# Will this change to a Trainium2 kernel pass its check?

The kernel runs 3 model parts in a row (unet, rnnt, qwen05) on the 8 cores of one Trainium2 chip. It is written with Tile and Bass and kept as a source tree under src/, which a build step joins into one file. The check builds it, runs it in the instruction-level simulator with the race detector on, and compares the outputs with a reference. The source before the change passes.

## The change

~~~diff
--- a/src/common/exchange.py
+++ b/src/common/exchange.py
@@ -1,12 +1,14 @@
+from src.common.order import behind
 from src.common.shapes import CORES
 ALL = [list(range(CORES))]
-def gather(k, dst, src, pattern, stream="main", **sizes):
-    _send(k, dst, src, stream, sizes, repeat=pattern)
+def gather(k, dst, src, pattern, stream="main", after=None, **sizes):
+    _send(k, dst, src, stream, sizes, after, repeat=pattern)
 def scatter(k, dst, src, pattern, stream="main", **sizes):
-    _send(k, dst, src, stream, sizes, rearrange=pattern)
-def _send(k, dst, src, stream, sizes, **word):
+    _send(k, dst, src, stream, sizes, None, rearrange=pattern)
+def _send(k, dst, src, stream, sizes, after, **word):
     with k.tc.collective(replica_groups=ALL, shared_outs=[dst], sems=1, stream=stream) as cc:
         (recv,) = cc.sems
         inc = cc.remote_dma_broadcast_einops(dst, src, remote_sem=recv, sizes=sizes or None, **word)
+        behind(k, cc.last_trigger.ins, after)
         cc.wait_inc(recv, inc, acquire=[dst])
 
--- a/src/common/output.py
+++ b/src/common/output.py
@@ -1,5 +1,4 @@
 from src.common.exchange import gather
-from src.common.order import queued
 from src.common.shapes import BF16, CORES, P, RUN
 class Rows:
     def __init__(self, k, n, part, own, ch):
@@ -11,12 +10,11 @@
         for t in range(tiles):
             k.nc.tensor.transpose(ps[:, t, :], y[:, t, :], k.consts.ident[:])
         k.nc.vector.tensor_copy(self.rows[:], ps[:].rearrange("p t c -> p (t c)"))
-    def send(self):
+    def send(self, after=None):
         self.every = self.k.nc.dram_tensor(self.name, [self.own // RUN, CORES, RUN, self.ch], BF16)
-        gather(self.k, self.every[:, :, :, :], self.rows[:], "R (i s) c -> S i R s c", stream="rows", s=RUN)
-    def store(self, engine, after=None):
+        gather(self.k, self.every[:, :, :, :], self.rows[:], "R (i s) c -> S i R s c", stream="rows", after=after, s=RUN)
+    def store(self, engine):
         first = self.own * CORES * int(self.part or 0)
         out = self.k.outs[self.n][first : first + self.own * CORES, :].rearrange("(i r s) c -> i r s c", r=CORES, s=RUN)
-        dma = engine.dma_start(out=out, in_=self.every[:, :, :, :])
-        queued(self.k, dma.ins, after)
+        engine.dma_start(out=out, in_=self.every[:, :, :, :])
 
--- a/src/qwen/attention.py
+++ b/src/qwen/attention.py
@@ -18,14 +18,14 @@
         self.mix, self.p, self.tot, self.pt = k.sb(f"q_mix{h}", [P, PER, OWN], BF16), {}, {}, {}
     def scores(self, i, g):
         k, nc, h, part = self.k, self.k.nc, self.h, slice(g * D, g * D + D)
-        w, ps = h * EACH + i, k.ps("qs_ps", [ROWS, WINDOWS, CORES, RUN], bank=4 + g)
+        w, ps = h * EACH + i, k.ps("qs_ps", [ROWS, WINDOWS, CORES, RUN], bank=4 - 2 * i + g)
         heads = self.q[part, i].rearrange("p m s -> p (m s)")
         for b in range(h + 1):
             n = EACH if b < h else i + 1
             nc.tensor.matmul(ps[:, b * EACH : b * EACH + n], lhsT=heads, rhs=self.keys[b][part, :n], start=b == 0, stop=False, skip_group_check=True)
         nc.tensor.matmul(ps[:, w], lhsT=self.spread, rhs=self.mask, start=False, stop=True, skip_group_check=True)
-        self.p[i, g] = k.sb(f"qp{g}", [ROWS, WINDOWS * P], BF16)
-        self.tot[i, g] = exponents(k, "qw", ps[:, : w + 1].rearrange("q i r s -> q (i r s)"), self.p[i, g][:, : (w + 1) * P], g)
+        self.p[i, g] = k.sb(f"qp{h}{i}{g}", [ROWS, WINDOWS * P], BF16)
+        self.tot[i, g] = exponents(k, "qw", ps[:, : w + 1].rearrange("q i r s -> q (i r s)"), self.p[i, g][:, : (w + 1) * P], f"{i}{g}")
     def turned(self, i, g):
         k = self.k
         k.nc.vector.reciprocal(out=self.tot[i, g][:], in_=self.tot[i, g][:])
@@ -46,11 +46,14 @@
         for i in range(EACH):
             for g in range(GROUPS):
                 self.scores(i, g)
-            yield
+        yield
+        for i in range(EACH):
+            if i:
+                self.mixed(i - 1)
             for g in range(GROUPS):
                 self.turned(i, g)
             yield
-            self.mixed(i)
+        self.mixed(EACH - 1)
         yield
 def add_attention(k, l, h, x, mix, name):
     nc, out = k.nc, k.sb(name, [P, TILES, OWN], F32)
--- a/src/qwen/feed.py
+++ b/src/qwen/feed.py
@@ -3,11 +3,11 @@
 from src.common.norm import over_rows, over_tiles
 from src.common.shapes import ACT, ALU, BF16, CORES, F32, P
 from src.qwen.config import OWN, TILES, TOKENS, UNIT_TILES
-from src.qwen.project import row_factor
+from src.qwen.project import row_factor, squares_summed
 def spread_rows(k, l, h, x, vec):
     nc, xg, out = k.nc, k.sb(f"q_xg{h}", [P, TILES, OWN], F32), k.sb(f"q_h{h}", [P, TILES, OWN], BF16)
     nc.gpsimd.tensor_tensor(out=xg[:], in0=x[:], in1=over_rows(vec["g_m", l], OWN), op=ALU.mult)
-    factor = row_factor(k, h, x, bank=5)
+    factor = row_factor(k, h, squares_summed(k, h, x, bank=5))
     nc.vector.tensor_tensor(out=out[:], in0=xg[:], in1=over_tiles(factor[:], TILES), op=ALU.mult)
     every = k.sb(f"h_all{h}", [P, CORES, TILES * OWN], BF16)
     gather(k, every[:], out[:].rearrange("p t n -> p (t n)"), "R p f -> S p R f", stream=f"rows_of_{h}")
@@ -26,7 +26,7 @@
         nc.vector.tensor_tensor(out=hid[:size, m, :], in0=gate[:size], in1=flat[:, 1], op=ALU.mult)
         if m == 0:
             k.stream.window(f"units{l}{h}", mm)
-        yield
+        yield mm
 def shares(k, l, h, hid):
     nc, w = k.nc, k.stream[f"qwen_down{l}"]
     part = k.sb(f"part{h}", [P, CORES, TILES * OWN], BF16)
--- a/src/qwen/layer.py
+++ b/src/qwen/layer.py
@@ -7,7 +7,7 @@
 from src.qwen.rows import first_rows, result
 class Qwen:
     def __init__(self, k, pid):
-        self.k, self.x, self.queries, self.every, self.sent, self.parts = k, [None] * HALVES, {}, {}, {}, {}
+        self.k, self.x, self.queries, self.every, self.sent, self.parts, self.first = k, [None] * HALVES, {}, {}, {}, {}, {}
         self.tables = load.Tables(k, pid)
         self.keys, self.values = ([[None] * HALVES for _ in range(LAYERS)] for _ in range(2))
     def prepare(self):
@@ -16,7 +16,9 @@
     def begin(self, h, y1):
         self.x[h] = first_rows(self.k, h, y1)
     def project(self, l, h):
-        self.queries[h], self.every[h] = project_half(self.k, l, h, self.x[h], self.vec, self.tables)
+        if l:
+            self.settle(h)
+        self.queries[h], self.every[h] = yield from project_half(self.k, l, h, self.x[h], self.vec, self.tables)
     def attend(self, l, h):
         k, q, every = self.k, self.queries[h], self.every[h]
         self.keys[l][h], self.values[l][h], first = every, *value_tiles(k, h, every)
@@ -27,9 +29,14 @@
         yield
         self.sent[h] = spread_rows(k, l, h, self.x[h], self.vec)
         yield
+    def side(self, l, h):
+        yield from self.project(l, h)
+        yield from self.attend(l, h)
     def feed(self, l, h):
         hid = self.k.sb(f"hid{h}", [P, len(UNIT_TILES), TOKENS], BF16)
-        yield from units(self.k, l, h, self.sent[h], hid)
+        for mm in units(self.k, l, h, self.sent[h], hid):
+            self.first.setdefault(f"units{l}{h}", mm)
+            yield
         self.parts[h] = yield from shares(self.k, l, h, hid)
     def settle(self, h):
         self.x[h] = add_shares(self.k, h, self.x[h], self.parts[h], f"q_xa{h}")
--- a/src/qwen/plan.py
+++ b/src/qwen/plan.py
@@ -6,11 +6,13 @@
     ITEMS += [(f"{name}{h}", size) for name, size in (
         ("q_xa", 896), ("q_xb", 896), ("q_xg", 896), ("q_sq", 448), ("q_v", 128), ("q_y", 128), ("q_t", 128), ("q_h", 448),
         ("kv_t", 256), ("kv_b", 128), ("k_cos", 128), ("k_sin", 128), ("kv_send", 128), ("kv_all", 1024), ("v_keys", 512),
-        ("q_q", 448), ("q_mix", 448), ("q_pair", 256), ("h_all", 3584), ("hid", 2560), ("qp", 1024), ("qpt", 896), ("qw_max", 32), ("qw_sum", 32), ("gate", 1024), ("rows1", 1280))]
+        ("q_q", 448), ("q_mix", 448), ("q_pair", 256), ("h_all", 3584), ("hid", 2560), ("qp", 1024), ("qpt", 896), ("qw_max0", 32), ("qw_sum0", 32), ("qw_max1", 32), ("qw_sum1", 32), ("gate", 1024), ("rows1", 1280))]
 ITEMS += [("q_f", 896), ("q_b", 448), ("q_cos", 896), ("q_sin", 896)]
 PLAN = lay(*SHARED, [(f"{name}{h}", 3584) for h in range(2) for name in ("part", "parts")]) | lay(*REST, ITEMS)
 for h in range(2):
     PLAN[f"q_out{h}"] = PLAN[f"q_h{h}"]
     PLAN[f"rows2{h}"] = PLAN[f"h_all{h}"]
     PLAN[f"v_flat{h}"] = PLAN[f"q_xg{h}"]
+    for g in range(2):
+        PLAN[f"qp{h}0{g}"], PLAN[f"qp{h}1{g}"] = PLAN[f"qp{g}"], PLAN[f"hid{h}"] + 1024 * g
 
--- a/src/qwen/project.py
+++ b/src/qwen/project.py
@@ -3,13 +3,14 @@
 from src.common.norm import column_sums, over_rows, over_tiles, rsqrt
 from src.common.shapes import ACT, ALU, BF16, CORES, D, F32, P
 from src.qwen.config import CH, EACH, EPS, OWN, PER, RUN, TILES
-def row_factor(k, h, x, bank):
-    nc, sq = k.nc, k.sb(f"q_sq{h}", [P, TILES, OWN], BF16)
-    nc.scalar.activation(out=sq[:], in_=x[:], func=ACT.Square)
-    tot = column_sums(k, "rms_ps", sq, bank)
+def squares_summed(k, h, x, bank):
+    sq = k.sb(f"q_sq{h}", [P, TILES, OWN], BF16)
+    k.nc.scalar.activation(out=sq[:], in_=x[:], func=ACT.Square)
+    return column_sums(k, "rms_ps", sq, bank)
+def row_factor(k, h, tot):
     v, y, t = (k.sb(f"{n}{h}", [P, OWN], F32) for n in ("q_v", "q_y", "q_t"))
-    nc.vector.tensor_scalar(out=v[:], in0=tot[:], scalar1=1.0 / CH, scalar2=EPS, op0=ALU.mult, op1=ALU.add)
-    rsqrt(nc, y[:], v[:], t[:])
+    k.nc.vector.tensor_scalar(out=v[:], in0=tot[:], scalar1=1.0 / CH, scalar2=EPS, op0=ALU.mult, op1=ALU.add)
+    rsqrt(k.nc, y[:], v[:], t[:])
     return y
 def rotate(k, names, x, trig, rot, ps, out, like):
     nc, n = k.nc, x.shape[1]
@@ -18,15 +19,12 @@
     nc.gpsimd.tensor_tensor(out=a[:], in0=x, in1=over_tiles(trig[:, 0], n), op=ALU.mult)
     nc.vector.tensor_tensor(out=b[:], in0=ps, in1=over_tiles(trig[:, 1], n), op=ALU.mult)
     nc.vector.tensor_tensor(out=out, in0=like(a[:]), in1=like(b[:]), op=ALU.add)
-def keys_values(k, l, h, xg, factor, vec, trig, rot):
+def keys_values(k, l, h, ps, factor, vec, trig, rot):
     nc = k.nc
-    ps = k.ps("kv_ps", [P, 2, OWN], bank=5)
-    for n, name in enumerate("kv"):
-        project(nc, ps[:, n, :], k.stream[f"qwen_{name}{l}"], 0, xg)
     t, b, send = k.sb(f"kv_t{h}", [P, 2, OWN], F32), k.sb(f"kv_b{h}", [P, 1, OWN], BF16), k.sb(f"kv_send{h}", [P, 2, OWN], BF16)
     nc.vector.tensor_tensor(out=t[:], in0=ps[:], in1=over_tiles(factor[:], 2), op=ALU.mult)
     nc.vector.tensor_scalar(out=b[:, 0, :], in0=t[:, 0, :], scalar1=vec["b_k", l], scalar2=None, op0=ALU.add)
-    nc.vector.tensor_scalar(out=send[:, 1, :], in0=t[:, 1, :], scalar1=vec["b_v", l], scalar2=None, op0=ALU.add)
+    nc.scalar.activation(out=send[:, 1, :], in_=t[:, 1, :], func=ACT.Identity, bias=vec["b_v", l], scale=1.0)
     rot_ps = k.ps("krot_ps", [P, 1, OWN], bank=6)
     rotate(k, (f"k_cos{h}", f"k_sin{h}"), b[:], trig[:, 0:2], rot, rot_ps[:], send[:, 0:1, :], lambda v: v)
     every = k.sb(f"kv_all{h}", [P, CORES, 2 * OWN], BF16)
@@ -38,12 +36,9 @@
         n = tiles.stop - tiles.start
         k.nc.vector.tensor_tensor(out=f[out, odd : 7 : 2, :], in0=ps[src, tiles, :], in1=over_tiles(factor[src, :], n), op=ALU.mult)
     return f
-def queries(k, l, h, xg, factor, vec, trig, rot):
-    nc, ps = k.nc, k.ps("q_ps", [P, TILES, OWN], bank=7)
-    for m in range(TILES):
-        project(nc, ps[:, m, :], k.stream[f"qwen_q{l}"], m, xg)
+def queries(k, l, h, ps, factor, vec, trig, rot):
     f, b, q = pair_heads(k, ps, factor), k.sb("q_b", [P, PER, OWN], BF16), k.sb(f"q_q{h}", [P, EACH, PER, RUN], BF16)
-    nc.vector.tensor_tensor(out=b[:], in0=f[:], in1=over_rows(vec["b_q", l], OWN), op=ALU.add)
+    k.nc.vector.tensor_tensor(out=b[:], in0=f[:], in1=over_rows(vec["b_q", l], OWN), op=ALU.add)
     rot_ps = k.ps("qrot_ps", [P, PER, OWN], bank=6)
     rotate(k, ("q_cos", "q_sin"), b[:], trig[:, 2:4], rot, rot_ps[:], q[:].rearrange("p i m s -> p m i s"),
            lambda v: v.rearrange("p m (i s) -> p m i s", i=EACH))
@@ -51,8 +46,18 @@
 def project_half(k, l, h, x, vec, tables):
     xg = k.sb(f"q_xg{h}", [P, TILES, OWN], BF16)
     k.nc.vector.tensor_tensor(out=xg[:], in0=x[:], in1=over_rows(vec["g_a", l], OWN), op=ALU.mult)
-    factor = row_factor(k, h, x, bank=7)
+    kv_ps, q_ps = k.ps("kv_ps", [P, 2, OWN], bank=5), k.ps("q_ps", [P, TILES, OWN], bank=7)
+    for n, name in enumerate("kv"):
+        project(k.nc, kv_ps[:, n, :], k.stream[f"qwen_{name}{l}"], 0, xg)
+    tot = squares_summed(k, h, x, bank=6)
+    for m in range(TILES):
+        project(k.nc, q_ps[:, m, :], k.stream[f"qwen_q{l}"], m, xg)
+    factor = row_factor(k, h, tot)
+    yield
     trig = tables.trig[:, :, h * OWN : (h + 1) * OWN]
-    every = keys_values(k, l, h, xg, factor, vec, trig, tables.rot)
-    return queries(k, l, h, xg, factor, vec, trig, tables.rot), every
+    every = keys_values(k, l, h, kv_ps, factor, vec, trig, tables.rot)
+    yield
+    q = queries(k, l, h, q_ps, factor, vec, trig, tables.rot)
+    yield
+    return q, every
 
--- a/src/schedule.py
+++ b/src/schedule.py
@@ -10,6 +10,7 @@
 from src.unet.load import loads as unet_loads
 from src.windows import WINDOWS
 A, B = 0, 1
+WOVEN = "sm sm sm smm sm sm sm sm s"
 def run(k):
     pid = k.nc.partition_id()
     k.stream = Stream(k, unet_loads(k.ins) + rnnt_loads(k.ins) + qwen_loads(k.ins), WINDOWS)
@@ -28,29 +29,22 @@
         rows0.send()
         through(rnnt.finish(A))
         qwen.begin(A, rnnt.y1[A])
-        qwen.project(0, A)
+        through(qwen.project(0, A))
         rnnt.steps(2, 4)
         weave(qwen.attend(0, A), rnnt.finish(B), "ms ms ms ms mmm")
         qwen.begin(B, rnnt.y1[B])
-        qwen.project(0, B)
         rows0.store(k.nc.sync)
-        weave(qwen.feed(0, A), qwen.attend(0, B), "mmm s m s m s m s m s")
+        weave(qwen.feed(0, A), qwen.side(0, B), WOVEN)
         for rows in rnnt.rows:
-            rows.send()
-        qwen.settle(A)
-        qwen.project(1, A)
-        weave(qwen.feed(0, B), qwen.attend(1, A), "mm s m s m s m s m s m s")
+            rows.send(after=qwen.first["units00"])
+        weave(qwen.feed(0, B), qwen.side(1, A), WOVEN)
         for rows in rnnt.rows:
             rows.store(k.nc.sync)
-        qwen.settle(B)
-        qwen.project(1, B)
-        weave(qwen.feed(1, A), qwen.attend(1, B), "mmm s m s m s m s m s")
+        weave(qwen.feed(1, A), qwen.side(1, B), WOVEN)
         qwen.settle(A)
         ends = [qwen.result(A)]
-        chain = qwen.feed(1, B)
-        next(chain)
-        ends[0].send()
-        through(chain)
+        through(qwen.feed(1, B))
+        ends[0].send(after=qwen.first["units11"])
         ends[0].store(k.nc.sync)
         qwen.settle(B)
         ends.append(qwen.result(B))
~~~

## Review

The diff moves score tiles to banks 4 - 2 * i + g, gives qp{h}1{g} tiles bytes of hid, delays sends by an after argument, and reorders projections. This listing is to show which files src holds, so that memory placement, banks and order helpers can be located.

~~~text
$ wc -l src/*
    1 src/NAME
  206 src/build.py
   23 src/common/arena.py
    8 src/common/batch.py
   18 src/common/consts.py
   11 src/common/exchange.py
   52 src/common/groupnorm.py
   11 src/common/kernel.py
    6 src/common/matmul.py
   19 src/common/norm.py
   17 src/common/order.py
   21 src/common/output.py
   28 src/common/section.py
   13 src/common/shapes.py
   14 src/common/softmax.py
   40 src/common/stream.py
   24 src/common/vectors.py
   13 src/common/warm.py
   10 src/common/weave.py
   18 src/main.py
   61 src/qwen/attention.py
   12 src/qwen/config.py
   52 src/qwen/feed.py
   37 src/qwen/layer.py
   59 src/qwen/load.py
   15 src/qwen/plan.py
   57 src/qwen/project.py
   14 src/qwen/rows.py
    9 src/rnnt/config.py
   26 src/rnnt/layer.py
   17 src/rnnt/load.py
   51 src/rnnt/mlp.py
    8 src/rnnt/plan.py
   79 src/rnnt/steps.py
   58 src/schedule.py
   45 src/unet/attention.py
    8 src/unet/config.py
   33 src/unet/layer.py
   25 src/unet/load.py
   12 src/unet/output.py
   11 src/unet/plan.py
   44 src/unet/qkv.py
   68 src/unet/resnet.py
   10 src/windows.py
 1364 total
~~~

The listing showed 44 files, with src/common/arena.py, order.py and src/qwen/plan.py as small files that likely decide placement and order. What does each line of order.py contain for order?

~~~text
$ grep -rnE . src/common/order.py
1:from contextlib import contextmanager
2:from concourse import mybir
3:SYNC = mybir.DependencyInfo(mybir.DependencyClass.Sync, mybir.DependencyReason.DATA)
4:QUEUE = mybir.DependencyInfo(mybir.DependencyClass.NoSync, mybir.DependencyReason.SCHED_ONLY)
5:def behind(k, ins, other):
6:    if other is not None:
7:        k.tc.add_manual_dep(ins, other.ins.name, SYNC, reason="held back")
8:def queued(k, ins, other):
9:    if other is not None and not k.by_hand:
10:        k.tc.add_manual_dep(ins, other.ins.name, QUEUE, reason="queued")
11:@contextmanager
12:def by_hand(k):
13:    e = mybir.EngineType
14:    with k.tc.manual_schedule(engines={e.PE, e.Activation, e.DVE, e.SP}):
15:        k.by_hand = True
16:        yield
17:        k.by_hand = False
~~~

Order.py line 14 puts PE, Activation, DVE and SP under a manual schedule. How does src/qwen/attention.py allocate score banks, qp, qpt and mix, and which instructions use them?

~~~text
$ cat -n src/qwen/attention.py | sed -n '1,61p'
1	from src.common.matmul import accumulate, project
2	from src.common.shapes import ALU, BF16, CORES, D, F32, P
3	from src.common.softmax import divided, exponents, turn
4	from src.qwen.config import EACH, GROUPS, OWN, PER, ROWS, RUN, TILES, WINDOWS
5	def value_tiles(k, h, every):
6	    nc, ps = k.nc, k.ps("vt_ps", [P, EACH, P], bank=6, dtype=BF16)
7	    flat, out = k.sb(f"v_flat{h}", [P, EACH, CORES, RUN], BF16), k.sb(f"v_keys{h}", [P, EACH, P], BF16)
8	    first = nc.gpsimd.tensor_copy(flat[:], every[:, :, 1, :].rearrange("p r (i s) -> p i r s", i=EACH))
9	    for i in range(EACH):
10	        nc.tensor.transpose(ps[:, i, :], flat[:, i].rearrange("p r s -> p (r s)"), k.consts.ident[:])
11	    nc.vector.tensor_copy(out[:], ps[:])
12	    return out, first
13	class Attention:
14	    def __init__(self, k, h, q, keys, values, tables):
15	        self.k, self.h, self.q, self.values = k, h, q, values
16	        self.keys = [every[:, :, 0, :].rearrange("p r (i s) -> p i r s", s=RUN) for every in keys]
17	        self.spread, self.mask = tables.spread[:].rearrange("s m t -> s (m t)"), tables.mask[:].rearrange("s (r t) -> s r t", r=CORES)
18	        self.mix, self.p, self.tot, self.pt = k.sb(f"q_mix{h}", [P, PER, OWN], BF16), {}, {}, {}
19	    def scores(self, i, g):
20	        k, nc, h, part = self.k, self.k.nc, self.h, slice(g * D, g * D + D)
21	        w, ps = h * EACH + i, k.ps("qs_ps", [ROWS, WINDOWS, CORES, RUN], bank=4 + g)
22	        heads = self.q[part, i].rearrange("p m s -> p (m s)")
23	        for b in range(h + 1):
24	            n = EACH if b < h else i + 1
25	            nc.tensor.matmul(ps[:, b * EACH : b * EACH + n], lhsT=heads, rhs=self.keys[b][part, :n], start=b == 0, stop=False, skip_group_check=True)
26	        nc.tensor.matmul(ps[:, w], lhsT=self.spread, rhs=self.mask, start=False, stop=True, skip_group_check=True)
27	        self.p[i, g] = k.sb(f"qp{g}", [ROWS, WINDOWS * P], BF16)
28	        self.tot[i, g] = exponents(k, "qw", ps[:, : w + 1].rearrange("q i r s -> q (i r s)"), self.p[i, g][:, : (w + 1) * P], g)
29	    def turned(self, i, g):
30	        k = self.k
31	        k.nc.vector.reciprocal(out=self.tot[i, g][:], in_=self.tot[i, g][:])
32	        self.pt[i, g] = k.sb(f"qpt{g}", [P, WINDOWS, ROWS], BF16)
33	        turn(k, self.p.pop((i, g)), self.h * EACH + i + 1, k.ps("qpt_ps", [P, WINDOWS, ROWS], bank=6, dtype=BF16), self.pt[i, g],
34	             k.nc.vector.tensor_copy if g else k.nc.scalar.copy)
35	    def mixed(self, i):
36	        k, w = self.k, self.h * EACH + i
37	        ps, pair = k.ps("qmix_ps", [ROWS, GROUPS, D], bank=7), k.sb(f"q_pair{self.h}", [ROWS, GROUPS, D], BF16)
38	        for g in range(GROUPS):
39	            accumulate(k.nc, ps[:, g, :], ((self.pt[i, g][:, j, :], self.values[j // EACH][:, j % EACH, g * D : g * D + D]) for j in range(w + 1)))
40	        for g in range(GROUPS):
41	            divided(k, pair[:, g, :], ps[:, g, :], self.tot[i, g][:])
42	        back = k.ps("qback_ps", [P, ROWS], bank=7, dtype=BF16)
43	        k.nc.tensor.transpose(back[:], pair[:].rearrange("q g d -> q (g d)"), k.consts.ident[:ROWS, :ROWS])
44	        self.last = k.nc.scalar.copy(self.mix[:, :, i * RUN : (i + 1) * RUN], back[:].rearrange("p (m s) -> p m s", m=PER))
45	    def run(self):
46	        for i in range(EACH):
47	            for g in range(GROUPS):
48	                self.scores(i, g)
49	            yield
50	            for g in range(GROUPS):
51	                self.turned(i, g)
52	            yield
53	            self.mixed(i)
54	        yield
55	def add_attention(k, l, h, x, mix, name):
56	    nc, out = k.nc, k.sb(name, [P, TILES, OWN], F32)
57	    ps = k.ps("qo_ps", [P, TILES, OWN], bank=4)
58	    for m in range(TILES):
59	        project(nc, ps[:, m, :], k.stream[f"qwen_o{l}"], m, mix)
60	    nc.vector.tensor_tensor(out=out[:], in0=ps[:], in1=x[:], op=ALU.add)
61	    return out
~~~

Attention.py line 21 puts scores on banks 4 and 5 before the change, with qpt_ps on 6, qmix_ps on 7 and qo_ps on 4; the change adds banks 2 and 3 for i equal to 1. Which banks and tiles do units and shares in src/qwen/feed.py use, and with which instructions?

~~~text
$ cat -n src/qwen/feed.py | sed -n '1,52p'
1	from src.common.exchange import gather, scatter
2	from src.common.matmul import accumulate
3	from src.common.norm import over_rows, over_tiles
4	from src.common.shapes import ACT, ALU, BF16, CORES, F32, P
5	from src.qwen.config import OWN, TILES, TOKENS, UNIT_TILES
6	from src.qwen.project import row_factor
7	def spread_rows(k, l, h, x, vec):
8	    nc, xg, out = k.nc, k.sb(f"q_xg{h}", [P, TILES, OWN], F32), k.sb(f"q_h{h}", [P, TILES, OWN], BF16)
9	    nc.gpsimd.tensor_tensor(out=xg[:], in0=x[:], in1=over_rows(vec["g_m", l], OWN), op=ALU.mult)
10	    factor = row_factor(k, h, x, bank=5)
11	    nc.vector.tensor_tensor(out=out[:], in0=xg[:], in1=over_tiles(factor[:], TILES), op=ALU.mult)
12	    every = k.sb(f"h_all{h}", [P, CORES, TILES * OWN], BF16)
13	    gather(k, every[:], out[:].rearrange("p t n -> p (t n)"), "R p f -> S p R f", stream=f"rows_of_{h}")
14	    return every
15	def units(k, l, h, every, hid):
16	    nc, rows = k.nc, every[:].rearrange("p r (t n) -> p t r n", t=TILES)
17	    for m, size in enumerate(UNIT_TILES):
18	        ps = k.ps("unit_ps", [P, 2, CORES, OWN], bank=m % 2)
19	        for n, name in enumerate(("gate", "up")):
20	            w = k.stream[f"qwen_{name}{l}"]
21	            mm = accumulate(nc, ps[:size, n], ((w[:, t, m * P : m * P + size], rows[:, t]) for t in range(TILES)))
22	        gate = k.sb(f"gate{m % 2}", [P, TOKENS], F32)
23	        flat = ps[:size].rearrange("p n r t -> p n (r t)")
24	        nc.scalar.activation(out=gate[:size], in_=flat[:, 0], func=ACT.Tanh, scale=0.5)
25	        nc.vector.scalar_tensor_tensor(out=gate[:size], in0=gate[:size], scalar=1.0, in1=flat[:, 0], op0=ALU.add, op1=ALU.mult)
26	        nc.vector.tensor_tensor(out=hid[:size, m, :], in0=gate[:size], in1=flat[:, 1], op=ALU.mult)
27	        if m == 0:
28	            k.stream.window(f"units{l}{h}", mm)
29	        yield
30	def shares(k, l, h, hid):
31	    nc, w = k.nc, k.stream[f"qwen_down{l}"]
32	    part = k.sb(f"part{h}", [P, CORES, TILES * OWN], BF16)
33	    by_tile = part[:].rearrange("p r (t n) -> p t r n", t=TILES)
34	    for a in range(0, TILES, 2):
35	        b = min(a + 2, TILES)
36	        ps = k.ps("wd_ps", [P, 2, CORES, OWN], bank=2 + a // 2 % 2)
37	        for m in range(a, b):
38	            accumulate(nc, ps[:, m - a], ((w[:size, t, m * P : (m + 1) * P], hid[:size, t].rearrange("p (r n) -> p r n", r=CORES))
39	                                          for t, size in enumerate(UNIT_TILES)))
40	        (nc.scalar.copy if a // 2 % 2 else nc.vector.tensor_copy)(by_tile[:, a:b], ps[:, : b - a])
41	        if b < TILES:
42	            yield
43	    parts = k.sb(f"parts{h}", [P, CORES, TILES * OWN], BF16)
44	    scatter(k, parts[:], part[:], "R p S f -> S p R f", stream=f"parts{h}")
45	    yield
46	    return parts
47	def add_shares(k, h, x, parts, name):
48	    nc, tot = k.nc, k.ps("tot_ps", [P, TILES * OWN], bank=6)
49	    accumulate(nc, tot[:], ((k.consts.half[:], parts[:, r, :]) for r in range(CORES)))
50	    out = k.sb(name, [P, TILES, OWN], F32)
51	    nc.vector.tensor_tensor(out=out[:], in0=tot[:].rearrange("p (t n) -> p t n", t=TILES), in1=x[:], op=ALU.add)
52	    return out
~~~

Feed.py line 18 puts unit_ps on banks 0 and 1 and line 36 puts wd_ps on banks 2 and 3, the same banks that score tiles of i equal to 1 now take. How does the arena allocate banks and SBUF tiles?

~~~text
$ cat -n src/common/arena.py | sed -n '1,23p'
1	from src.common.shapes import F32, P, nbytes
2	RING = 0, 154368
3	KEEP = 154368, 158528
4	ACTS = 158528, 212480
5	BANK = 2048
6	def lay(start, end, items):
7	    out, at = {}, start
8	    for name, size in items:
9	        out[name], at = at, at + (size + 31) // 32 * 32
10	    assert at <= end, f"plan needs {at - end} bytes more"
11	    return out
12	class Arena:
13	    def __init__(self, sbuf, psum, plan):
14	        self.sbuf, self.psum, self.plan = sbuf, psum, plan
15	    def sb(self, name, shape, dtype=F32, at=None):
16	        at = self.plan[name] if at is None else at
17	        return self.sbuf.tile(list(shape), dtype, name=name, tag=name, offset=at)
18	    def ps(self, name, shape, bank, dtype=F32):
19	        cols = 1
20	        for n in shape[1:]:
21	            cols *= n
22	        assert shape[0] <= P and bank * BANK + cols * nbytes(dtype) <= 8 * BANK, name
23	        return self.psum.tile(list(shape), dtype, name=name, tag=f"{name}{bank}", offset=bank * BANK)
~~~

Arena.py lines 15 to 23 place sb tiles by plan or offset and ps tiles at bank * BANK with a tag of name and bank. The change edits the ITEMS and the PLAN of src/qwen/plan.py and places qp{h}1{g} at hid offsets. What does the whole of plan.py place, in which order, and between which bounds?

~~~text
$ grep -rnE . src/qwen/plan.py
1:from src.common.arena import ACTS, lay
2:SHARED = ACTS[0], ACTS[0] + 14976
3:REST = SHARED[1], ACTS[1]
4:ITEMS = []
5:for h in range(2):
6:    ITEMS += [(f"{name}{h}", size) for name, size in (
7:        ("q_xa", 896), ("q_xb", 896), ("q_xg", 896), ("q_sq", 448), ("q_v", 128), ("q_y", 128), ("q_t", 128), ("q_h", 448),
8:        ("kv_t", 256), ("kv_b", 128), ("k_cos", 128), ("k_sin", 128), ("kv_send", 128), ("kv_all", 1024), ("v_keys", 512),
9:        ("q_q", 448), ("q_mix", 448), ("q_pair", 256), ("h_all", 3584), ("hid", 2560), ("qp", 1024), ("qpt", 896), ("qw_max", 32), ("qw_sum", 32), ("gate", 1024), ("rows1", 1280))]
10:ITEMS += [("q_f", 896), ("q_b", 448), ("q_cos", 896), ("q_sin", 896)]
11:PLAN = lay(*SHARED, [(f"{name}{h}", 3584) for h in range(2) for name in ("part", "parts")]) | lay(*REST, ITEMS)
12:for h in range(2):
13:    PLAN[f"q_out{h}"] = PLAN[f"q_h{h}"]
14:    PLAN[f"rows2{h}"] = PLAN[f"h_all{h}"]
15:    PLAN[f"v_flat{h}"] = PLAN[f"q_xg{h}"]
~~~

Do the pages of docs say how tiles placed at an offset wait for other tiles on the same bytes, and where do they speak of sends?

~~~text
$ grep -rnE 'offset=|at the same (bytes|offset|place)|placed|shared_outs|last_trigger|stream=|wait_inc' docs
(library or docs, not printed)
~~~

The grep pointed to docs/trainium-docs/programming-models/02-tile.md line 48 for overlapping offsets, line 87 for other cores' writes and line 329 for where a wait_inc is traced. What are the rules on overlapping tiles: which later use of an older tile is refused, and when is a wait added?

~~~text
$ cat -n docs/trainium-docs/programming-models/02-tile.md | sed -n '46,96p'
(library or docs, not printed)
~~~

02-tile.md line 48 says a first write waits for the last use of tiles written earlier on those bytes; line 62 has the compile end in a deadlock where a single instruction reads a tile and writes a different tile on shared bytes. Where do the libraries define last_trigger, which the change passes to behind, and the collective with its shared_outs?

~~~text
$ grep -rnE 'last_trigger|shared_outs|def collective|def remote_dma_broadcast_einops' lib/concourse
(library or docs, not printed)
~~~

lib/concourse/tile.py names last_trigger at lines 638, 715, 976, 1008 and 1105. Schedule.py runs steps(2, 4) between project(0, A) and the scores on banks 2 and 3. Where does src/rnnt/steps.py place its PSUM tiles, and until which instruction are they held?

~~~text
$ cat -n src/rnnt/steps.py | sed -n '1,79p'
1	from src.common.section import Section
2	from src.common.shapes import ACT, ALU, BF16, F32, P
3	from src.common.warm import warm
4	from src.rnnt.config import BATCHES, OWN, RUN, SLOTS, TILES, WARM
5	BANK = 512
6	def first_state(k, hc_rows):
7	    nc = k.nc
8	    ps = k.ps("hc_ps", [P, TILES, 2 * RUN], bank=6, dtype=BF16)
9	    for t in range(TILES):
10	        nc.tensor.transpose(ps[:, t, :], hc_rows[:, t * P : (t + 1) * P], k.consts.ident[: 2 * RUN, : 2 * RUN])
11	    h, c = k.sb("h_init", [P, TILES, RUN], BF16), k.sb("cell", [P, TILES, RUN], F32)
12	    nc.vector.tensor_scalar(out=h[:], in0=ps[:, :, :RUN], scalar1=2.0, scalar2=None, op0=ALU.mult)
13	    nc.vector.tensor_scalar(out=c[:], in0=ps[:, :, RUN:], scalar1=2.0, scalar2=None, op0=ALU.mult)
14	    return h, c
15	def block(k, name, t, slot, u):
16	    at = (SLOTS[slot] * TILES + u) * P
17	    return k.stream["rnnt_" + name][:, t, at : at + P]
18	def biases(k, b_in):
19	    batches, rows = [], 4 * TILES
20	    for n, us in enumerate(BATCHES):
21	        ps = k.ps(f"gates{n}", [P, len(us), BANK], bank=us[0])
22	        for j, u in enumerate(us):
23	            for pair in (0, 2):
24	                first, second = (SLOTS[pair + i] * TILES + u for i in (0, 1))
25	                pick = k.consts.twice[:rows, min(first, second) : max(first, second) + 1 : TILES]
26	                pick = (pick if first < second else pick[:, ::-1]).unsqueeze(2).to_broadcast([rows, 2, OWN])
27	                out = ps[:, j, pair * OWN : (pair + 2) * OWN].rearrange("p (g n) -> p g n", g=2)
28	                k.nc.tensor.matmul(out, lhsT=b_in[:], rhs=pick, start=pair == 0, stop=False, skip_group_check=True)
29	        batches.append(ps)
30	    return batches
31	def drive(k, batches, x):
32	    x2 = k.sb("x_twice", [P, TILES, OWN], BF16)
33	    k.nc.vector.tensor_scalar(out=x2[:], in0=x[:, :, :OWN], scalar1=2.0, scalar2=None, op0=ALU.mult)
34	    warm(k, WARM, None)
35	    for ps, us in zip(batches, BATCHES):
36	        for j, u in enumerate(us):
37	            for slot in range(4):
38	                for t in range(TILES):
39	                    k.nc.tensor.matmul(ps[:, j, slot * OWN : (slot + 1) * OWN], lhsT=block(k, "in", t, slot, u), rhs=x2[:, t, :],
40	                                       start=False, stop=False, skip_group_check=True)
41	class Recurrence:
42	    def __init__(self, k, batches, state, cell, trail):
43	        self.k, self.batches, self.first, self.state, self.cell, self.trail = k, batches, state, state, cell, trail
44	        self.weights = k.stream["rnnt_back"]
45	        self.scratch = [[k.sb(f"{name}{n}", shape, F32) for name, shape in (
46	            ("sig", [P, len(us), 3, RUN]), ("tan", [P, len(us), RUN]), ("prod", [P, len(us), RUN]), ("tcell", [P, len(us), RUN]))]
47	            for n, us in enumerate(BATCHES)]
48	    def add(self, n, i, tiles, last):
49	        for j, u in enumerate(BATCHES[n]):
50	            for slot in range(4):
51	                at = slot * OWN + i * RUN
52	                for t in tiles:
53	                    mm = self.k.nc.tensor.matmul(self.batches[n][:, j, at : at + RUN], lhsT=block(self.k, "back", t, slot, u), rhs=self.state[:, t, :],
54	                                                 start=False, stop=last and t == tiles[-1], skip_group_check=True)
55	        return mm
56	    def update(self, s, n, i, gates_ready):
57	        nc, us, cols = self.k.nc, BATCHES[n], slice(i * RUN, (i + 1) * RUN)
58	        u, (sig, tan, old, tc), cell = slice(us[0], us[-1] + 1), self.scratch[n], self.cell
59	        gates = self.batches[n][:, :, : 4 * OWN].rearrange("p u (g n) -> p u g n", g=4)
60	        stt = nc.vector.scalar_tensor_tensor
61	        a = s.run("act", lambda: nc.scalar.activation(out=sig[:], in_=gates[:, :, 0:3, cols], func=ACT.Tanh, scale=0.25), [gates_ready])
62	        b = s.run("act", lambda: nc.scalar.activation(out=tan[:], in_=gates[:, :, 3, cols], func=ACT.Tanh, scale=0.5))
63	        c = s.run("dve", lambda: stt(out=old[:], in0=sig[:, :, 1], scalar=1.0, in1=cell[:, u], op0=ALU.add, op1=ALU.mult), [a])
64	        d = s.run("dve", lambda: stt(out=tan[:], in0=sig[:, :, 0], scalar=1.0, in1=tan[:], op0=ALU.add, op1=ALU.mult), [b])
65	        e = s.run("dve", lambda: stt(out=cell[:, u], in0=old[:], scalar=0.5, in1=tan[:], op0=ALU.mult, op1=ALU.add), [c, d])
66	        f = s.run("act", lambda: nc.scalar.activation(out=tc[:], in_=cell[:, u], func=ACT.Tanh, scale=0.5), [e])
67	        return s.run("dve", lambda: stt(out=self.trail[:, u, cols], in0=sig[:, :, 2], scalar=1.0, in1=tc[:], op0=ALU.add, op1=ALU.mult), [f])
68	    def steps(self, first, last):
69	        early, late = list(BATCHES[0]), list(BATCHES[1])
70	        tiles = [self.weights, *([] if first else [self.first]), self.cell, self.trail, *self.batches, *sum(self.scratch, [])]
71	        with Section(self.k, f"steps{first}", tiles, lane=0) as s:
72	            done = ()
73	            for i in range(first, last):
74	                s.run("pe", lambda: self.add(0, i, early, False), done[:1], mark=False)
75	                ready = s.run("pe", lambda: self.add(0, i, late, True), done[1:])
76	                one = self.update(s, 0, i, ready)
77	                ready = s.run("pe", lambda: self.add(1, i, early + late, True), done)
78	                done = one, self.update(s, 1, i, ready)
79	                self.state = self.trail[:, :, i * RUN : (i + 1) * RUN]
~~~

Steps.py line 21 places gates tiles by bank us[0], which the activations at lines 61 and 62 in Section read. What does Section declare at its exit, so that scores on banks 2 and 3 wait for those reads?

~~~text
$ cat -n src/common/section.py | sed -n '1,28p'
1	ENGINES = {"pe": "tensor", "act": "scalar", "dve": "vector"}
2	LANES = 3
3	def semaphores(k):
4	    return [{e: k.tc.alloc_semaphore(f"lane{n}_{e}") for e in ENGINES} for n in range(LANES)]
5	class Section:
6	    def __init__(self, k, name, tiles, lane=0):
7	        self.k, self.tiles, self.sems, self.done = k, tiles, k.lanes[lane], {}
8	        self.count, self.seen = dict.fromkeys(ENGINES, 0), {}
9	        self.guard = k.tc.tile_critical(name=name, done=self.done)
10	    def __enter__(self):
11	        self.guard.__enter__()
12	        return self
13	    def run(self, engine, make, after=(), mark=True):
14	        eng = getattr(self.k.nc, ENGINES[engine])
15	        for other, count in after:
16	            if self.seen.get((engine, other), 0) < count:
17	                eng.wait_ge(self.sems[other], count)
18	                self.seen[engine, other] = count
19	        ins = make()
20	        if mark:
21	            self.count[engine] += 1
22	            ins.then_inc(self.sems[engine], 1)
23	        return engine, self.count[engine]
24	    def __exit__(self, *error):
25	        for engine, count in self.count.items():
26	            if count:
27	                self.done[self.sems[engine], count] = self.tiles
28	        return self.guard.__exit__(*error)
~~~

Section line 27 lists every gates tile as done on each engine's count, so the first write of scores on banks 2 and 3 waits for the activations. What is the held trigger in tile.py, lines 952 to 1010?

~~~text
$ cat -n lib/concourse/tile.py | sed -n '952,1020p'
(library or docs, not printed)
~~~

In tile.py the call at lines 989 to 1004 returns a hostgen trigger and line 1008 keeps it as last_trigger, the instruction that behind holds back. Does the changed kernel pass the check?

## Verdict

1. The change computes all four score tiles in one step, takes banks 2 and 3 and hid bytes for i = 1, weaves projections into the feed, and holds sends behind unit matmuls.
2. qp on hid: hid is 2560 bytes, qp needs 1024 + 1024. attend(l, h) ends before feed(l, h) writes hid, and shares of the earlier layer (feed.py 38) was traced before. 02-tile.md line 48 makes the first write of a tile placed with offset= wait for the last use of tiles written earlier on its bytes.
3. Banks 2 and 3: wd_ps is read within its step (feed.py 36-40), exponents reads scores within theirs. gates tiles are covered by section.py 27.
4. kv_ps (bank 5) and q_ps (bank 7) live across yields; the woven feed uses banks 0 to 3, and side steps between use bank 6.
5. Plan: each half takes 17920 bytes, 2 * 17920 + 3136 = 38976, which equals REST, 53952 - 14976. The assertion allows equality.
6. Sends: units00 and units11 are traced before their sends; the held trigger (tile.py 1008) waits on earlier PE work.
7. tot tiles have separate slots.
8. The heaviest risk, a cycle through reused bytes, comes out ordered. Pool's scheduled order and the dependence code inside Tile were not read, and that is weighed as a small open risk.

Forecast: passes.

## The check

~~~text
tile_stack_unet_rnnt_qwen05.py: 42 modules, 1212 lines
Relative error of output 0 in the simulator: 2.865e-03
Relative error of output 1 in the simulator: 3.731e-03
Relative error of output 2 in the simulator: 4.201e-03
1 passed
~~~

## What the pass rests on

The check passed, as the verdict said, with relative errors of 2.865e-03, 3.731e-03 and 4.201e-03. Taken away here is only the separate placement of the second query block's exponents, on which scoring both blocks before turning the first depends. Does the kernel still order without it?

The placement of qp{h}1{g} on the bytes of hid lets exponents of i = 1 be written before turned(0, g) reads those of i = 0. On the bytes of qp{g}, the exponent for (1, 1) must wait for the transposes of (0, 1). Those transposes reuse bank 6 and wait for the scalar copy of (0, 0), which stands behind the exponent for (1, 1) in Activation's program order. That closes a cycle, and Tile's scheduler should likely refuse the kernel at the build.

~~~diff
--- a/src/qwen/plan.py
+++ b/src/qwen/plan.py
@@ -14,5 +14,5 @@
     PLAN[f"rows2{h}"] = PLAN[f"h_all{h}"]
     PLAN[f"v_flat{h}"] = PLAN[f"q_xg{h}"]
     for g in range(2):
-        PLAN[f"qp{h}0{g}"], PLAN[f"qp{h}1{g}"] = PLAN[f"qp{g}"], PLAN[f"hid{h}"] + 1024 * g
+        PLAN[f"qp{h}0{g}"], PLAN[f"qp{h}1{g}"] = PLAN[f"qp{g}"], PLAN[f"qp{g}"]
 
~~~

Deadlock at the build is likely: Tile's scheduler should find no order, with the exponent for i = 1 in attend(0, A) waiting for the bytes of a qp tile of i = 0; the simulator likely never starts.

~~~text
tile_stack_unet_rnnt_qwen05.py: 42 modules, 1212 lines
E   concourse.bass_interp.DeadlockException: Deadlock detected!
E   Tile kv_all0_3147 (needed by I-3148, InstRemoteDMABroadcastHostgenTriggerAnt from src/common/exchange.py:9) is waiting for a slot of tag 'kv_all0' (without tag= or offset=, a tile's tag is its name) of pool 'arena' (bufs=1); all of that tag's slots are held by kv_all0_1883.
E   Tile qpt_ps_2259 (needed by I-2260, InstMatmult from src/common/softmax.py:11) is waiting for a slot of tag 'qpt_ps6' of pool 'banks' (bufs=1); all of that tag's slots are held by qpt_ps_2254.
E   Tile qp011_2218 (needed by I-2222, InstActivation from src/common/softmax.py:6) is waiting for a slot of tag 'qp011' (without tag= or offset=, a tile's tag is its name) of pool 'arena' (bufs=1); live tiles on the bytes of that tag's free slots: qp001_2202.
E   If the tiles on a line above must be live at the same time, raise bufs= for their tag or give some of them another tag.
E   If tiles on the same bytes must be live at the same time, give one of them other bytes, for example with offset= or a larger ring window.
Core 0 deadlocked waiting for tile slot kv_all0_3147 (space=SB, bytes=131072, tag=Some("kv_all0_arena_95")) in I-3148
Core 0 deadlocked waiting for tile slot qpt_ps_2259 (space=PSUM, bytes=262144, tag=Some("qpt_ps6_banks_98")) in I-2260
Core 0 deadlocked waiting for tile slot qp011_2218 (space=SB, bytes=131072, tag=Some("qp011_arena_95")) in I-2222
(cores stuck: [0]; every core's waits and its program are in check.log)
1 failed
~~~

## Why

In the changed src/qwen/attention.py, the scores of i = 0 and i = 1 are traced before turned(0, g); the changed src/qwen/plan.py puts qp{h}1{g} on bytes of hid{h}, and the check passed. With qp{h}1{g} on the bytes of qp{g}, Tile's scheduler stopped at the build: the activation needing qp011 waited on the live qp001, and one qpt_ps tile for the slot of another. This fits a cycle: the transposes of (0, 1) wait for the scalar copy of (0, 0), traced after the exponent of (1, 1) on Activation, and that exponent waits for those transposes. The runs do not isolate the score banks or the held sends.

The two blocks' exponents held on shared bytes where turned(0, g) was traced before scores(1, g), and on separate bytes where it came after; shared bytes failed there.

Read before the verdict: src/qwen/attention.py:1-61, src/qwen/feed.py:1-52, src/common/arena.py:1-23, docs/trainium-docs/programming-models/02-tile.md:46-96, src/rnnt/steps.py:1-79, src/common/section.py:1-28, lib/concourse/tile.py:952-1020.
